# Will this change to a Trainium2 kernel pass its check?

The kernel runs 3 model parts in a row (opt350, modernb, gemma1b) on the 8 cores of one Trainium2 chip. It is written with Tile and Bass and kept as a source tree under src/, which a build step joins into one file. The check builds it, runs it in the instruction-level simulator with the race detector on, and compares the outputs with a reference. The source before the change passes.

## The change

~~~diff
--- a/src/gemma1b/layer.py
+++ b/src/gemma1b/layer.py
@@ -33,11 +33,11 @@
     g.w.update(cx.stream.run(plan.projections(cx, g, ("wq",)), after=[t.down_free], cond=cx.sp.pid == 0))
     values(cx, g, 1)
     g.w["wo"] = cx.stream.load(*plan.rows(cx, "w_o", g.wo[:]), after=[m.kv_used])
+EARLY, BEFORE_X2, BEHIND_X2 = (("wgate", 0, 6),), (("wgate", 6, 9), ("wup", 0, 9), ("wdown", 0, 4)), (("wdown", 4, 8),)
 def mlp_weights(cx, g, m):
-    plan.mlp_load(cx, g, (("wdown", 0, 4),), [m.q_used, m.heads_free])
-    plan.mlp_load(cx, g, LAST, [m.up_free], cx.sp.pid != 0)
-LAST = (("wgate", 0, 9), ("wup", 0, 9), ("wdown", 4, 8))
-BEFORE_X2, BEHIND_X2 = (("wgate", 0, 9), ("wup", 0, 4)), (("wup", 4, 9), ("wdown", 4, 8))
+    plan.mlp_load(cx, g, EARLY, [m.up_free], cx.sp.pid == 0)
+    plan.mlp_load(cx, g, (("wgate", 0, 9), ("wup", 0, 9)), [m.up_free], cx.sp.pid != 0)
+    plan.mlp_load(cx, g, (("wdown", 0, 8),), [m.picked], cx.sp.pid != 0)
 def small(cx, g):
     cache.clear_new(cx, g)
     g.weighted = factor_weights(cx, g)
@@ -46,7 +46,7 @@
     with section(cx, "gemma1b_tokens"):
         projected = project_tokens(cx, g, g.w, m.y1T, [m.picked])
         marks = heads(cx, g, m.y1T, projected)
-        plan.mlp_load(cx, g, BEFORE_X2, [marks[0], m.up_free], cx.sp.pid == 0)
+        plan.mlp_load(cx, g, BEFORE_X2, [marks[0]], cx.sp.pid == 0)
 def attention(cx, g):
     with section(cx, "gemma1b_attention"):
         load_table(cx, Exp)
--- a/src/gemma1b/plan.py
+++ b/src/gemma1b/plan.py
@@ -13,7 +13,7 @@
     view = lambda lo, n: cx.up[:, lo:lo + KT * n].rearrange("p (j c) -> p j c", j=KT)
     t.wk, t.wv, t.wq = view(0, E), view(KT * E, E), view(2 * KT * E, 1024)
     t.wo = m.place("g_wo", "west", 0, [128, 8, D])
-    t.wdown = m.place("g_wdown", "west", 18432, [108, 8, D])
+    t.wdown = m.place("g_wdown", "west", 27648, [108, 8, D])
     t.gain4 = m.place("g_gain4", "const", 2432, [128, OUT4])
     at = SMALL
     def small(name, shape, dtype=F32):
--- a/src/schedule.py
+++ b/src/schedule.py
@@ -26,8 +26,8 @@
     place_consts(cx)
     t, m, g = opt_plan.place(cx), modernb_plan.place(cx), gemma_plan.place(cx)
     y0_in = cx.mem.place("y0_in", "eastmid", 17408, [96, 4, 1024])
-    y0_in2 = cx.mem.place("y0_in2", "west", 43008, [96, 4, 1024])
-    y1_in = cx.mem.place("y1_in", "west", 36864, [96, 4, 768])
+    y0_in2 = cx.mem.place("y0_in2", "west", 18432, [96, 4, 1024])
+    y1_in = cx.mem.place("y1_in", "west", 46080, [96, 4, 768])
     cx.mem.expose(y0_in, y0_in2, y1_in)
     acc = cx.duos[3]
     flat = lambda x: x[:, :, :].rearrange("p a c -> p (a c)")
@@ -61,27 +61,27 @@
                      lambda: gemma.turn_norming(cx, g))
         gemma.first_values(cx, g)
         modernb.keys(cx, m, t.y0, t.y0_marks, lambda: opt.rest(cx, t))
-    with exchange.to_zero(cx, slots(y0_in, 48), [t.y0[0:48, :]], long=True):
-        modernb.queries(cx, m, lambda sent: gemma.attention_weights(cx, g, m, t, sent))
+    halves = [a + b for a, b in zip(slots(y0_in, 48), slots(y0_in2, 48))]
+    modernb.queries(cx, m, lambda sent: gemma.attention_weights(cx, g, m, t, sent))
+    with exchange.to_zero(cx, halves, [t.y0[0:48, :], t.y0[48:96, :]], long=True):
         modernb.windows(cx, m, acc)
     modernb.attention(cx, m, acc)
     with exchange.from_zero(cx, g.got[:], [g.pack[:, r, :] for r in range(8)]):
         modernb.feed(cx, m, acc, lambda: gemma.small(cx, g), lambda: gemma.mlp_weights(cx, g, m))
         gemma.tokens(cx, g, m)
-    with exchange.to_zero(cx, slots(y1_in, 48), [m.y1[:]], long=True):
-        modernb.out(cx, m, acc)
+    modernb.out(cx, m, acc)
     x2 = g.x2[:].rearrange("p j c -> p (j c)")
     with exchange.gather(cx, g.x2all[:].rearrange("p r j c -> p r (j c)"), x2, "R p c -> S p R c"):
         gemma.attention(cx, g)
-    with exchange.to_zero(cx, slots(y0_in2, 48), [t.y0[48:96, :]], long=True):
+    with exchange.to_zero(cx, slots(y1_in, 48), [m.y1[:]], long=True):
         pass
     store(cx, outs[0], t.y0, y0_in, 96, 0, 48)
+    store(cx, outs[0], t.y0, y0_in2, 96, 48, 96)
     store(cx, outs[1], m.y1, y1_in, 48, 0, 48)
     quarter = [slice(288 * q, 288 * q + 288) for q in range(4)]
     with exchange.to_zero(cx, [[g.parts[16 * r:16 * r + 16, cut] for cut in quarter] for r in range(1, 8)],
                           [g.part_out[32 * q:32 * q + 16, :] for q in range(4)], last=True):
         gemma.feed(cx, g)
-    store(cx, outs[0], t.y0, y0_in2, 96, 48, 96)
     gemma.last(cx, g)
     for q, cut in enumerate(quarter):
         (nc.sync, nc.scalar)[q % 2].dma_start(out=outs[2][:, cut], in_=g.y2[32 * q:32 * q + 16, :])
~~~

## Review

The change moves g_wdown, y0_in2 and y1_in inside the west area, reorders the MLP weight loads and merges two exchanges to core 0. This look opens src/schedule.py to see in which order the kernel runs its sections and where the three tiles are placed and exposed.

~~~text
$ cat -n src/schedule.py | sed -n '1,80p'
1	from src.common import exchange
2	from src.common.arena import F32
3	from src.common.consts import build_consts32, place_consts
4	from src.common.core import Core
5	from src.common.rings import Side
6	from src.common.section import section
7	from src.gemma1b import layer as gemma
8	from src.gemma1b import plan as gemma_plan
9	from src.modernb import layer as modernb
10	from src.modernb import plan as modernb_plan
11	from src.opt350 import layer as opt
12	from src.opt350 import plan as opt_plan
13	def slots(tile, rows):
14	    return [[tile[rows * (r // 4):rows * (r // 4) + rows, r % 4, :]] for r in range(7)]
15	def store(cx, out, own, tile, rows, lo, hi):
16	    nc, n = cx.nc, hi - lo
17	    nc.sync.dma_start(out=out[lo:hi, :], in_=own[lo:hi, :])
18	    theirs = out[rows:8 * rows, :].rearrange("(r p) f -> p r f", p=rows)[lo:hi]
19	    for at, first, ranks in ((0, 0, 4), (n, 4, 3)):
20	        nc.sync.dma_start(out=theirs[:, first:first + ranks], in_=tile[at:at + n, 0:ranks, :], cond=cx.sp.pid == 0)
21	def run(tc, ins, outs):
22	    nc = tc.nc
23	    cx = Core(tc, ins, outs)
24	    cx.side = Side(cx.duos[3])
25	    cx.stat = cx.mem.place("stat", "const", 7168, [128, 64], F32)
26	    place_consts(cx)
27	    t, m, g = opt_plan.place(cx), modernb_plan.place(cx), gemma_plan.place(cx)
28	    y0_in = cx.mem.place("y0_in", "eastmid", 17408, [96, 4, 1024])
29	    y0_in2 = cx.mem.place("y0_in2", "west", 43008, [96, 4, 1024])
30	    y1_in = cx.mem.place("y1_in", "west", 36864, [96, 4, 768])
31	    cx.mem.expose(y0_in, y0_in2, y1_in)
32	    acc = cx.duos[3]
33	    flat = lambda x: x[:, :, :].rearrange("p a c -> p (a c)")
34	    with exchange.alltoall(cx, t.heads[:], t.mixT[:], "R p (S c) -> S p R c"):
35	        with section(cx, "opt350_heads"):
36	            opt.begin(cx, t)
37	            modernb.begin(cx, m)
38	            gemma_plan.load_gain(cx, g)
39	            build_consts32(cx)
40	            opt.heads(cx, t)
41	    tokens = [[flat(t.x1P[:, d, 4 * h:4 * h + 4, :]) for d in range(3)] for h in (0, 1)]
42	    with exchange.four(cx, tokens[0] + tokens[1]) as peers:
43	        modernb.constants(cx, m, lambda: opt.open_project(cx, t), lambda: opt.spread_gains(cx, t), lambda sent: (
44	            modernb.weights(cx, m, 1, [sent])))
45	        opt.project(cx, t)
46	        for h in (0, 1):
47	            peers.send(tokens[h], [flat(t.x1T[:, 4 * h:4 * h + 4, :])] * 3, h == 1)
48	    with exchange.four(cx, [flat(x) for half in t.part_in for x in half]) as peers:
49	        opt.up_own(cx, t, lambda sent: (gemma.keys(cx, g, 0, [sent, t.east_free]), gemma.keys(cx, g, 1, [t.wo_free]),
50	                                        modernb.weights(cx, m, 2, [])))
51	        opt.peers(cx, t)
52	        peers.send([flat(x) for x in t.part_in[0]], [flat(x) for x in t.part_out[0]], False)
53	        opt.peers_rest(cx, t)
54	        peers.send([flat(x) for x in t.part_in[1]], [flat(x) for x in t.part_out[1]], True)
55	        modernb.slots(cx, m)
56	    pieces = lambda x: [flat(x[:, 6 * h:6 * h + 6, :]) for h in (0, 1)]
57	    links = {-2: ([flat(m.kv[0])], [flat(m.last)]), -1: (pieces(m.kv[1]), pieces(m.mine)),
58	             1: (pieces(m.kv[2]), pieces(m.mine)), 2: ([flat(m.kv[3])], [flat(m.first)])}
59	    with exchange.neighbours(cx, links):
60	        opt.down_own(cx, t, lambda sent: gemma.key_weights(cx, g, m, t, sent), lambda: gemma.turn_waiting(cx, g),
61	                     lambda: gemma.turn_norming(cx, g))
62	        gemma.first_values(cx, g)
63	        modernb.keys(cx, m, t.y0, t.y0_marks, lambda: opt.rest(cx, t))
64	    with exchange.to_zero(cx, slots(y0_in, 48), [t.y0[0:48, :]], long=True):
65	        modernb.queries(cx, m, lambda sent: gemma.attention_weights(cx, g, m, t, sent))
66	        modernb.windows(cx, m, acc)
67	    modernb.attention(cx, m, acc)
68	    with exchange.from_zero(cx, g.got[:], [g.pack[:, r, :] for r in range(8)]):
69	        modernb.feed(cx, m, acc, lambda: gemma.small(cx, g), lambda: gemma.mlp_weights(cx, g, m))
70	        gemma.tokens(cx, g, m)
71	    with exchange.to_zero(cx, slots(y1_in, 48), [m.y1[:]], long=True):
72	        modernb.out(cx, m, acc)
73	    x2 = g.x2[:].rearrange("p j c -> p (j c)")
74	    with exchange.gather(cx, g.x2all[:].rearrange("p r j c -> p r (j c)"), x2, "R p c -> S p R c"):
75	        gemma.attention(cx, g)
76	    with exchange.to_zero(cx, slots(y0_in2, 48), [t.y0[48:96, :]], long=True):
77	        pass
78	    store(cx, outs[0], t.y0, y0_in, 96, 0, 48)
79	    store(cx, outs[1], m.y1, y1_in, 48, 0, 48)
80	    quarter = [slice(288 * q, 288 * q + 288) for q in range(4)]
~~~

The order of sections is seen: lines 64 to 77 hold three exchange.to_zero blocks, and the three receive tiles are placed at lines 28 to 30. This look asks where src/gemma1b/plan.py places its tiles.

~~~text
$ cat -n src/gemma1b/plan.py | sed -n '1,80p'
1	from types import SimpleNamespace
2	from src.common.arena import F32
3	from src.gemma1b.config import BLK, D, E, HID, HID4, KT, OUT4, OWN, TOK
4	SMALL = 4608
5	def place(cx):
6	    m = cx.mem
7	    t = SimpleNamespace(w={}, turned_keys=0, keys_turned=[], staged={}, values=[])
8	    t.kT = m.place("g_kT", "east", 0, [128, OWN, 2, BLK, 128])
9	    t.kst = [m.place(f"g_kst{s}", "eastmid", 17408 + 8704 * s, [128, BLK, E]) for s in range(OWN)]
10	    t.v = m.place("g_v", "eastmid", 26112, [128, OWN, BLK + 1, E])
11	    t.wgate = m.place("g_wgate", "down", 0, [128, KT, HID])
12	    t.wup = m.place("g_wup", "down", 15552, [128, KT, HID])
13	    view = lambda lo, n: cx.up[:, lo:lo + KT * n].rearrange("p (j c) -> p j c", j=KT)
14	    t.wk, t.wv, t.wq = view(0, E), view(KT * E, E), view(2 * KT * E, 1024)
15	    t.wo = m.place("g_wo", "west", 0, [128, 8, D])
16	    t.wdown = m.place("g_wdown", "west", 18432, [108, 8, D])
17	    t.gain4 = m.place("g_gain4", "const", 2432, [128, OUT4])
18	    at = SMALL
19	    def small(name, shape, dtype=F32):
20	        nonlocal at
21	        size = (4 if dtype is F32 else 2)
22	        for n in shape[1:]:
23	            size *= n
24	        out = m.place(f"g_{name}", "act", at, shape, dtype)
25	        at += -(-size // 32) * 32
26	        return out
27	    bf = cx.ones.dtype
28	    t.pack = small("pack", [128, 8, 36], bf)
29	    t.got = small("got", [128, 36], bf)
30	    t.xq = small("xq", [128, KT, TOK], bf)
31	    t.xsq = small("xsq", [128, KT, TOK])
32	    t.xsum = small("xsum", [128, TOK])
33	    t.xsum6 = small("xsum6", [128, 6, TOK])
34	    t.part6 = small("part6", [128, 6, TOK])
35	    t.parts6 = small("parts6", [96, 3])
36	    t.ms6 = small("ms6", [96, 1])
37	    t.rstd6 = small("rstd6", [96, 1])
38	    t.diag6 = small("diag6", [96, 96])
39	    t.sq6 = small("sq6", [128, 6, 2, TOK])
40	    t.gain = small("gain", [128, 4, KT])
41	    t.gqk = small("gqk", [128, 5, 2])
42	    t.tail = small("tail", [1, 128], bf)
43	    t.x = small("x", [128, KT, OWN])
44	    t.xg1 = small("xg1", [128, KT, OWN])
45	    t.sq = small("sq", [128, KT, OWN])
46	    t.part2 = small("part2", [128, OWN], bf)
47	    t.ms2 = small("ms2", [128, OWN])
48	    t.rstd2 = small("rstd2", [128, OWN])
49	    t.vraw = small("vraw", [128, 2, TOK])
50	    t.qk = small("qk", [128, 5, 2, TOK])
51	    t.turn = small("turn", [128, 5, 2, TOK])
52	    t.turned = small("turned", [128, 5, 2, TOK])
53	    t.peak = small("peak", [128, 8])
54	    t.top = small("top", [8, 1])
55	    t.tops = small("tops", [8, OWN, BLK + 1, 4])
56	    t.pT = small("pT", [128, OWN, BLK + 1, 4], bf)
57	    t.sums = small("sums", [128, 8])
58	    t.rsum = small("rsum", [128, 8])
59	    t.mixT = small("mixT", [128, 8, OWN], bf)
60	    t.y = small("y", [128, KT, OWN])
61	    t.x2 = small("x2", [128, KT, OWN])
62	    t.x2all = small("x2all", [128, 8, KT, OWN])
63	    t.sq2 = small("sq2", [128, 8, KT, OWN])
64	    t.xg = small("xg", [128, KT, 32], bf)
65	    t.part4 = small("part4", [128, 32])
66	    t.high = small("high", [128, KT, 32], bf)
67	    t.low = small("low", [128, KT, 32], bf)
68	    t.ms4 = small("ms4", [128, 1])
69	    t.rstd4 = small("rstd4", [128, 1])
70	    t.sumsq = small("sumsq", [128, 1])
71	    t.gelu = small("gelu", [128, HID4], bf)
72	    t.hid = small("hid", [128, HID4], bf)
73	    t.hidT = small("hidT", [108, 2, 128], bf)
74	    t.part_out = small("part_out", [128, OUT4], bf)
75	    t.parts = small("parts", [128, D], bf)
76	    t.sum8 = small("sum8", [128, 32], bf)
77	    t.sum4 = small("sum4", [128, 32])
78	    t.squares = small("squares", [128, OUT4], bf)
79	    t.yg = small("yg", [128, OUT4])
80	    t.y2 = small("y2", [128, OUT4], bf)
~~~

g_wdown stands in west at 18432 and the change puts it at 27648; g_wgate and g_wup lie in down. This look opens the loader side of the change, src/gemma1b/layer.py, to see what BEFORE_X2 and BEHIND_X2 are handed to and which marks the old lists wait on.

~~~text
$ cat -n src/gemma1b/layer.py | sed -n '1,80p'
1	from concourse import mybir
2	from src.common.section import section
3	from src.common.ahead import load_table
4	from src.gemma1b import attention as att
5	from src.gemma1b import cache, plan
6	from src.gemma1b.finish import finish, residual
7	from src.gemma1b.heads import heads, new_value
8	from src.gemma1b.heads import project as project_tokens
9	from src.gemma1b.heads import weights as factor_weights
10	from src.gemma1b.mlp import down, hidden
11	from src.gemma1b.project import project
12	from src.modernb import plan as modernb_plan
13	Exp = mybir.ActivationFunctionType.Exp
14	Gelu = mybir.ActivationFunctionType.Gelu_apprx_tanh
15	def keys(cx, g, s, after):
16	    g.staged[s] = cx.stream.load(*plan.cache(cx, "k", s, g.kst[s][:]), after=after)
17	def values(cx, g, s, after=()):
18	    g.values.append(cx.stream.load(*plan.cache(cx, "v", s, g.v[:, s, 0:17, :]), after=after))
19	def turn_waiting(cx, g):
20	    cache.turn_keys(cx, g, cx.act, cx.dve)
21	def turn_norming(cx, g):
22	    for lanes in ((cx.act, cx.act), (cx.act, cx.act), (cx.act, cx.act), (cx.act,)):
23	        cache.turn_keys(cx, g, *lanes)
24	def key_weights(cx, g, m, t, sent):
25	    modernb_plan.load(cx, m, 3, [sent])
26	    g.w.update(cx.stream.run(plan.projections(cx, g, ("wk", "wv")), after=[t.up_free], cond=cx.sp.pid == 0))
27	def first_values(cx, g):
28	    with section(cx, "gemma1b_values"):
29	        cache.clear_values(cx, g)
30	        values(cx, g, 0, g.keys_turned)
31	def attention_weights(cx, g, m, t, sent):
32	    modernb_plan.load(cx, m, 4, [sent])
33	    g.w.update(cx.stream.run(plan.projections(cx, g, ("wq",)), after=[t.down_free], cond=cx.sp.pid == 0))
34	    values(cx, g, 1)
35	    g.w["wo"] = cx.stream.load(*plan.rows(cx, "w_o", g.wo[:]), after=[m.kv_used])
36	def mlp_weights(cx, g, m):
37	    plan.mlp_load(cx, g, (("wdown", 0, 4),), [m.q_used, m.heads_free])
38	    plan.mlp_load(cx, g, LAST, [m.up_free], cx.sp.pid != 0)
39	LAST = (("wgate", 0, 9), ("wup", 0, 9), ("wdown", 4, 8))
40	BEFORE_X2, BEHIND_X2 = (("wgate", 0, 9), ("wup", 0, 4)), (("wup", 4, 9), ("wdown", 4, 8))
41	def small(cx, g):
42	    cache.clear_new(cx, g)
43	    g.weighted = factor_weights(cx, g)
44	    cache.gains(cx, g)
45	def tokens(cx, g, m):
46	    with section(cx, "gemma1b_tokens"):
47	        projected = project_tokens(cx, g, g.w, m.y1T, [m.picked])
48	        marks = heads(cx, g, m.y1T, projected)
49	        plan.mlp_load(cx, g, BEFORE_X2, [marks[0], m.up_free], cx.sp.pid == 0)
50	def attention(cx, g):
51	    with section(cx, "gemma1b_attention"):
52	        load_table(cx, Exp)
53	        q = g.got[:, 0:16].rearrange("p (f h c) -> p f h c", f=2, h=4)
54	        k, v = (g.got[:, at:at + 4].rearrange("p (f c) -> p f c", f=2) for at in (16, 20))
55	        x = g.got[:, 24:36].rearrange("p (j c) -> p j c", j=6)
56	        cx.dve.tick(cx.dve.eng.tensor_copy(g.x[:, 0:6, :], x))
57	        cx.dve.tick(cx.dve.eng.tensor_copy(g.x[:, 6:9, :], x[:, 0:3, :]))
58	        r, duo, full = att.scores(cx, g, q, k, g.keys_turned)
59	        shifted = att.peak(cx, g, duo, full)
60	        value = new_value(cx, g, v, [])
61	        mix = att.weigh(cx, g, r, duo, shifted, [value, *g.values])
62	        load_table(cx, Gelu)
63	        plan.mlp_load(cx, g, BEHIND_X2, [project(cx, g, g.w, [mix])], cx.sp.pid == 0)
64	def feed(cx, g):
65	    with section(cx, "gemma1b_mlp"):
66	        down(cx, g, g.w, [hidden(cx, g, g.w)])
67	def last(cx, g):
68	    with section(cx, "gemma1b_residual"):
69	        rest = residual(cx, g)
70	    with section(cx, "gemma1b_finish"):
71	        finish(cx, g, rest)
~~~

layer.py line 37 loads wdown on each core behind m.q_used and m.heads_free. Hazards so far: west bytes shared with modernb tiles, lost waits for wdown and wgate, to_zero sources. Where do the modernb tiles lie?

~~~text
$ grep -rnE 'place\(|q_used|heads_free|up_free|picked|kv_used|down_free|expose|\.load\(' src/modernb
src/modernb/layer.py:12:    plan.load(cx, m, 0)
src/modernb/layer.py:14:    m.edge = cx.mem.place("m_edge", "act", 30 * 1024, [128, 512])
src/modernb/layer.py:31:    plan.load(cx, m, batch, after)
src/modernb/layer.py:38:        m.kv_used = qkv.keys_values(cx, m, m.w, [mark], [])
src/modernb/layer.py:42:        loads(m.q_used)
src/modernb/layer.py:59:        m.heads_free = add_heads(cx, m, m.w, acc, [mixT])
src/modernb/layer.py:60:        m.h2_mark = second_norm(cx, m, acc, m.heads_free)
src/modernb/layer.py:65:        m.up_free = cx.pe.last()
src/modernb/layer.py:66:        m.picked = mlp.down(cx, m, m.w, acc, hid)
src/modernb/mlp.py:41:    cx.act.see(t.picked)
src/modernb/plan.py:4:def place(cx):
src/modernb/plan.py:7:    t.wk = m.place("m_wk", "west", 0, [128, KT, D])
src/modernb/plan.py:8:    t.wv = m.place("m_wv", "west", 9216, [128, KT, D])
src/modernb/plan.py:9:    t.wq = m.place("m_wq", "west", 18432, [128, KT, D])
src/modernb/plan.py:10:    t.wo = m.place("m_wo", "west", 27648, [128, KT, D])
src/modernb/plan.py:11:    t.wdown = m.place("m_wdown", "west", 36864, [128, HT, D])
src/modernb/plan.py:12:    t.wgate = m.place("m_wgate", "down", 0, [128, KT, FF])
src/modernb/plan.py:13:    t.wup = m.place("m_wup", "down", 13824, [128, KT, FF])
src/modernb/plan.py:14:    t.mask = m.place("m_mask", "const", 7488, [128, WIN])
src/modernb/plan.py:15:    t.maskT = m.place("m_maskT", "const", 7840, [HALF, 2, OWN])
src/modernb/plan.py:16:    t.sel = m.place("m_sel", "const", 8032, [12, KT, HALF])
src/modernb/plan.py:17:    t.cosT = m.place("m_cosT", "const", 9088, [128, OWN], F32)
src/modernb/plan.py:18:    t.sinT = m.place("m_sinT", "const", 9280, [128, OWN], F32)
src/modernb/plan.py:19:    t.rot = m.place("m_rot", "const", 9472, [128, 128])
src/modernb/plan.py:20:    t.sign = m.place("m_sign", "const", 9728, [128, 1], F32)
src/modernb/plan.py:21:    t.kv = [m.place(f"m_kv{i}", "act", 17408 + 1280 * i, [128, 2 * KT, (EDGE, OWN, OWN, EDGE)[i]]) for i in range(4)]
src/modernb/plan.py:22:    t.first = m.place("m_first", "act", 15360, [128, 2 * KT, EDGE])
src/modernb/plan.py:23:    t.last = m.place("m_last", "act", 15872, [128, 2 * KT, EDGE])
src/modernb/plan.py:24:    t.h = m.place("m_h", "act", 0, [96, D])
src/modernb/plan.py:25:    t.hT = m.place("m_hT", "act", 1536, [128, KT, OWN])
src/modernb/plan.py:26:    t.kb = m.place("m_kb", "act", 2112, [128, KT, OWN])
src/modernb/plan.py:27:    t.k1 = m.place("m_k1", "act", 2688, [128, KT, OWN], F32)
src/modernb/plan.py:28:    t.k2 = m.place("m_k2", "act", 3840, [128, KT, OWN], F32)
src/modernb/plan.py:29:    t.qb = m.place("m_qb", "act", 4992, [128, KT, OWN])
src/modernb/plan.py:30:    t.q1 = m.place("m_q1", "act", 5568, [128, KT, OWN], F32)
src/modernb/plan.py:31:    t.q2 = m.place("m_q2", "act", 6720, [128, KT, OWN], F32)
src/modernb/plan.py:32:    t.mine = m.place("m_mine", "act", 7936, [128, 2 * KT, OWN])
src/modernb/plan.py:33:    t.qT = m.place("m_qT", "act", 9088, [128, KT, OWN])
src/modernb/plan.py:34:    t.win = m.place("m_win", "act", 9728, [128, 2 * KT, WIN])
src/modernb/plan.py:35:    t.turns = m.place("m_turns", "act", 35 * 1024, [OWN, 2, 4, 32])
(65 lines in all)
~~~

src/modernb/plan.py puts m_wq at west 18432, m_wo at 27648 and m_wdown at 36864, so the new g_wdown meets m_wo and m_wdown, y0_in2 meets m_wq, and y1_in meets the end of m_wdown. This look asks how to_zero sends, counts and waits with pairs of slots, and what long and last select.

~~~text
$ cat -n src/common/exchange.py | sed -n '76,140p'
76	def from_zero(cx, slot, sources):
77	    with cx.tc.collective(replica_groups=CHIP, shared_outs=[slot], sems=2, alternate_barrier_sems=True) as cc:
78	        yield
79	        cx.in_order()
80	        here, read = cc.sems
81	        for arm in cx.tc.SwitchCoreId(POOL, n=512):
82	            if arm.logical % 8 == 0:
83	                for r in (4, 1, 5, 2, 6, 3, 7, 0):
84	                    to, reach = rank_on_chip(arm, r)
85	                    mask = TO_ZERO if r >= 4 else 0xFFFF ^ TO_ZERO
86	                    assert mask & reach == mask
87	                    cc.remote_dma(slot, sources[r], remote_sem=here, pid=to.pnc, routing_id=to.rid, dma_engine_mask=mask,
88	                                  local_sem=read)
89	                cc.wait_inc(read, 8 * TO_ZERO.bit_count(), acquire_for_writing=sources, block_collective=True)
90	            else:
91	                cc.wait_entry_barrier(synchronizes=[slot])
92	        cc.wait_inc(here, TO_ZERO.bit_count(), acquire=[slot])
93	    cx.in_order()
94	@contextmanager
95	def to_zero(cx, slots, sources, long=False, last=False):
96	    every = [slot for theirs in slots for slot in theirs]
97	    count = len(sources) * TO_ZERO.bit_count()
98	    if long and cx.long is not None:
99	        cx.long[0].wait_entry_barrier(synchronizes=cx.long[1])
100	    with cx.tc.collective(replica_groups=CHIP, shared_outs=every, sems=2, alternate_barrier_sems=True,
101	                          stream="long" if long else None) as cc:
102	        cx.long = (cc, every) if long else cx.long
103	        yield
104	        cx.in_order()
105	        here, read = cc.sems
106	        for arm in cx.tc.SwitchCoreId(POOL, n=512):
107	            rank = arm.logical % 8
108	            if rank:
109	                to, mask = rank_on_chip(arm, 0)
110	                assert mask & TO_ZERO == TO_ZERO
111	                for slot, src in zip(slots[rank - 1], sources):
112	                    cc.remote_dma(slot, src, remote_sem=here, pid=to.pnc, routing_id=to.rid, dma_engine_mask=TO_ZERO,
113	                                  local_sem=read)
114	                cc.wait_inc(read, count, acquire_for_writing=sources, block_collective=not long)
115	            else:
116	                if last:
117	                    cc.wait_entry_barrier(synchronizes=every)
118	                    cx.long[0].wait_entry_barrier(synchronizes=cx.long[1])
119	                cc.wait_inc(here, 7 * count, acquire=every)
120	    cx.in_order()
~~~

Lines 95 to 120 show that to_zero enters a collective with shared_outs equal to every slot, then counts 8 per source, that is len(sources) times 8, and long blocks are chained through cx.long. This look asks how the memory arena is written: what place and expose record.

~~~text
$ grep -rnE '.*' src/common/arena.py
1:from concourse import mybir
2:BF = mybir.dt.bfloat16
3:F32 = mybir.dt.float32
4:SIZE = {BF: 2, F32: 4}
5:K = 1024
6:BASE = 16896
7:SPANS = {
8:    "const": (BASE, 10 * K),
9:    "east": (BASE + 10 * K, 30 * K),
10:    "mid": (BASE + 40 * K, 16 * K),
11:    "eastmid": (BASE + 10 * K, 46 * K),
12:    "up": (BASE + 56 * K, 32 * K),
13:    "down": (BASE + 88 * K, 32 * K),
14:    "west": (BASE + 120 * K, 51 * K),
15:    "act": (BASE + 171 * K, 36 * K),
16:}
17:class Arena:
18:    def __init__(self, nc):
19:        self.nc = nc
20:        self.placed, self.bytes, self.exposed = {}, {}, []
21:        self.duos = [nc.alloc_psum_tensor(f"duo{i}", [128, 1024], F32) for i in range(4)]
22:    def place(self, name, span, at, shape, dtype=BF):
23:        first, room = SPANS[span]
24:        size = SIZE[dtype]
25:        for n in shape[1:]:
26:            size *= n
27:        assert at % 32 == 0 and at + size <= room, (name, at, size, room)
28:        t = self.nc.alloc_sbuf_tensor_at(name, list(shape), dtype, offset=first + at)
29:        self.placed[name] = t
30:        self.bytes[t.name] = (first + at, first + at + size)
31:        return t
32:    def expose(self, *tensors):
33:        self.exposed += [self.bytes[t.name] for t in tensors]
34:    def private(self, t):
35:        if t.name not in self.bytes:
36:            return True
37:        lo, hi = self.bytes[t.name]
38:        return all(hi <= a or b <= lo for a, b in self.exposed)
39:    def tensors(self):
40:        return [*self.placed.values(), *self.duos]
~~~

Arena.place checks that the offset is a multiple of 32 and that the tile fits the room, west has 51 times 1024 bytes, which is 52224, and y1_in at 46080 plus 6144 ends there; private compares a tile with the exposed ranges, and m_wq at 18432 now overlaps y0_in2. This look asks what section.py's wrapper does on exit to a tile that is no longer private, such as m_wq.

~~~text
$ cat -n src/common/section.py | sed -n '1,40p'
1	from contextlib import contextmanager
2	def names_in(instructions):
3	    aps = [getattr(a, "bass_ap", None) for i in instructions for a in (*i.ins, *i.outs)]
4	    return {ap.tensor.name for ap in aps if ap is not None}
5	class Open:
6	    def __init__(self, cx, closer):
7	        self.cx, self.closer, self.done, self.count = cx, closer, {}, 0
8	    def close(self, tensors):
9	        self.closer.eng.wait_ge(*self.closer.last()).then_inc(self.cx.fin, 1)
10	        self.count += 1
11	        return self.set(self.count, tensors)
12	    def set(self, count, tensors):
13	        self.done[(self.cx.fin, count)] = [t[:] for t in tensors]
14	        return count
15	    def free(self, marks, *tensors):
16	        self.closer.see(*marks)
17	        self.close(tensors)
18	@contextmanager
19	def section(cx, name, closer=None, by_lanes=()):
20	    nc, closer = cx.nc, closer or cx.pool
21	    cx.in_order()
22	    before = {i.name for i in nc.all_instructions()}
23	    state = Open(cx, closer)
24	    with cx.tc.tile_critical(name=name, done=state.done):
25	        entered = state.close([])
26	        yield state
27	        for lane in cx.lanes:
28	            if lane is not closer and lane.n:
29	                closer.see(lane.last())
30	        seen = names_in(i for i in nc.all_instructions() if i.name not in before)
31	        early = {ap.tensor.name for aps in state.done.values() for ap in aps}
32	        late = [t for t in cx.mem.tensors() if t.name in seen - early]
33	        private = {t.name for t in late if cx.mem.private(t)} | {t.name for t in by_lanes}
34	        state.set(entered, [t for t in late if t.name in private])
35	        state.close([t for t in late if t.name not in private])
36	    cx.in_order()
~~~

section.py closes non-private tiles at the section's end and releases private ones at its start. This look opens src/modernb/layer.py: it must show in which order queries, windows, attention, feed and out run, since m_wq, m_wo and m_wdown sit under the new tiles.

~~~text
$ cat -n src/modernb/layer.py | sed -n '1,80p'
1	from concourse import mybir
2	from src.common.consts import N_FIRST, N_ROWS, turn_vectors
3	from src.common.section import section
4	from src.common.ahead import load_table
5	from src.modernb import bands, mlp, plan, qkv, scores, window
6	from src.modernb.enter import enter
7	from src.modernb.mix import mix
8	from src.modernb.probs import close_probs, open_probs
9	from src.modernb.project import add_heads, open_sum, second_norm
10	Gelu = mybir.ActivationFunctionType.Gelu_apprx_tanh
11	def begin(cx, m):
12	    plan.load(cx, m, 0)
13	    cx.read_pids(cx.sp)
14	    m.edge = cx.mem.place("m_edge", "act", 30 * 1024, [128, 512])
15	    m.tables = bands.load_turns(cx, m)
16	    m.built = bands.build(cx, m, m.edge)
17	    cx.dve.tick(cx.dve.eng.memset(m.v[:, :, :, 64:65], 1.0))
18	def constants(cx, m, first, then, loads):
19	    with section(cx, "modernb_constants", cx.sp):
20	        mark = first()
21	        r, duo = cx.ring.take(cx.pe)
22	        cx.ring.give(r, bands.finish(cx, m, m.edge, m.built, m.tables, duo))
23	        cx.marks["vcols"] = turn_vectors(cx, cx.later_vec, cx.side.take(cx.pe), N_FIRST, N_ROWS)
24	        cx.side.credit = [cx.marks["vcols"]]
25	        loads(mark)
26	        then()
27	def slots(cx, m):
28	    with section(cx, "modernb_slots"):
29	        bands.clear_slots(cx, m)
30	def weights(cx, m, batch, after):
31	    plan.load(cx, m, batch, after)
32	def keys(cx, m, y0, ready, meanwhile):
33	    with section(cx, "modernb_keys"):
34	        r, duo = cx.ring.take(cx.pe)
35	        mark = enter(cx, m, y0, ready, duo)
36	        cx.ring.give(r, mark, m.xT_mark)
37	        meanwhile()
38	        m.kv_used = qkv.keys_values(cx, m, m.w, [mark], [])
39	def queries(cx, m, loads):
40	    with section(cx, "modernb_queries"):
41	        m.q_mark = qkv.queries(cx, m, m.w)
42	        loads(m.q_used)
43	def windows(cx, m, acc):
44	    with section(cx, "modernb_windows"):
45	        m.pad = cx.pool.tick(cx.pool.eng.memset(m.pT[:, 1152:1216], 0.0))
46	        m.opened = scores.open_scores(cx, m, [])
47	        open_sum(cx, m, acc, [])
48	        m.kv_free = [window.cut(cx, cx.dve, m, 0, 6), window.cut(cx, cx.act, m, 6, 6)]
49	def attention(cx, m, acc):
50	    with section(cx, "modernb_attention"):
51	        scores.close_scores(cx, m, m.opened, [m.kv_free[0], m.q_mark])
52	        scores.lower(cx, m)
53	        v = window.values(cx, m, [m.kv_free[1]])
54	        probs = open_probs(cx, m, [])
55	        aug = scores.shift(cx, m)
56	        p = close_probs(cx, m, probs, aug)
57	        load_table(cx, Gelu)
58	        mixT = mix(cx, m, [*p, *v, m.pad])
59	        m.heads_free = add_heads(cx, m, m.w, acc, [mixT])
60	        m.h2_mark = second_norm(cx, m, acc, m.heads_free)
61	def feed(cx, m, acc, first, loads):
62	    with section(cx, "modernb_mlp"):
63	        first()
64	        hid = mlp.gate_up(cx, m, m.w, [m.h2_mark])
65	        m.up_free = cx.pe.last()
66	        m.picked = mlp.down(cx, m, m.w, acc, hid)
67	        loads()
68	def out(cx, m, acc):
69	    with section(cx, "modernb_out"):
70	        mlp.turn_out(cx, m, [mlp.keep(cx, m, acc)])
~~~

layer.py sets m.up_free at line 65 and m.picked at line 66, and calls loads after both at line 67. wdown now waits on m.picked on cores other than 0. This look asks which engine ends m.picked and which instructions read m_wdown in src/modernb/mlp.py.

~~~text
$ cat -n src/modernb/mlp.py | sed -n '1,60p'
1	from concourse import mybir
2	from src.common.matmul import standing
3	from src.modernb.config import HT, KT, OWN
4	from src.modernb.project import N
5	ALU = mybir.AluOpType
6	Gelu = mybir.ActivationFunctionType.Gelu_apprx_tanh
7	GROUPS = ((0, 5), (5, 9))
8	def gate_up(cx, t, w, ready):
9	    pe, act, dve, ring = cx.pe, cx.act, cx.dve, cx.ring
10	    pe.see(*ready)
11	    marks = []
12	    for lo, hi in GROUPS:
13	        r, duo = ring.take(pe)
14	        n = (hi - lo) * OWN
15	        full = []
16	        for b, name in ((0, "wgate"), (1, "wup")):
17	            pe.see(w[name])
18	            full.append(standing(cx, duo[:, b * 512:], getattr(t, name), t.h2T, hi - lo, OWN, first=lo))
19	        act.see(full[0])
20	        gelu = t.gelu[:, lo:hi, :].rearrange("p m c -> p (m c)")
21	        g = act.tick(act.eng.activation(gelu, duo[:, 0:n], Gelu))
22	        dve.see(full[1], g)
23	        hid = t.hidT[:, lo:hi, :].rearrange("p m c -> p (m c)")
24	        mark = dve.tick(dve.eng.tensor_tensor(hid, duo[:, 512:512 + n], gelu, ALU.mult))
25	        ring.give(r, g, mark)
26	        marks.append(mark)
27	    return marks
28	def down(cx, t, w, acc, ready):
29	    pe, dve = cx.pe, cx.dve
30	    for m in range(HT):
31	        if m in (0, 5):
32	            pe.see(w["wdown"], ready[m // 5])
33	        for c in range(KT):
34	            last = pe.eng.matmul(acc[:, c * OWN:(c + 1) * OWN], lhsT=t.wdown[:, m, c * 128:(c + 1) * 128],
35	                                 rhs=t.hidT[:, m, :], start=False, stop=m == HT - 1 and c == KT - 1, skip_group_check=True)
36	    full = pe.tick(last)
37	    y = acc[:, 0:N].rearrange("p (j c) -> p j c", j=KT)
38	    dve.see(full)
39	    return dve.tick(dve.eng.tensor_copy(t.y1T[:], y[:, :, 1:32:2]))
40	def keep(cx, t, acc):
41	    cx.act.see(t.picked)
42	    return cx.act.tick(cx.act.eng.copy(t.yT[:], acc[:, 0:N].rearrange("p (j c) -> p j c", j=KT)))
43	def turn_out(cx, t, ready):
44	    pe, dve, ring = cx.pe, cx.dve, cx.ring
45	    pe.see(*ready)
46	    r, duo = ring.take(pe)
47	    for j in range(KT):
48	        bank = (j >= 3) * 512 + (j % 3) * 128
49	        last = pe.eng.matmul(duo[0:OWN, bank:bank + 128], lhsT=t.yT[:, j, :], rhs=cx.ident[:], start=j % 3 == 0, stop=j % 3 == 2)
50	    dve.see(pe.tick(last))
51	    src = duo[0:OWN, :].rearrange("p (b c) -> p b c", b=2)[:, :, 0:384]
52	    mark = dve.tick(dve.eng.tensor_copy(t.y1[:].rearrange("p (b c) -> p b c", b=2), src))
53	    ring.give(r, mark)
~~~

m.picked is the DVE mark of mlp.py line 39 behind the PE mark full of line 36, so each matmul of m_wdown precedes it. This look asks where m.y1 lies, since it is now sent after gemma.attention, and what batches 3 and 4 load.

~~~text
$ cat -n src/modernb/plan.py | sed -n '36,75p'
36	    t.v = m.place("m_v", "act", 31 * 1024, [HALF, 2, 12, 65])
37	    t.pT = m.place("m_pT", "act", 22528, [HALF, 12 * 96 + 64])
38	    t.mix = m.place("m_mix", "act", 24960, [128, KT, 64])
39	    t.mixT = m.place("m_mixT", "act", 25728, [128, KT, OWN])
40	    t.neg = m.place("m_neg", "act", 14080, [128, KT], F32)
41	    t.shift = m.place("m_shift", "act", 14112, [128, KT, 2])
42	    t.aug = m.place("m_aug", "act", 14144, [12, 128])
43	    t.rsum = m.place("m_rsum", "act", 14080, [128, KT], F32)
44	    t.xT = m.place("m_xT", "act", 26752, [128, KT, OWN])
45	    t.c = m.place("m_c", "act", 25216, [128, KT, OWN], F32)
46	    t.cg = m.place("m_cg", "act", 3840, [128, KT, OWN], F32)
47	    t.vb = m.place("m_vb", "act", 2112, [128, KT, OWN])
48	    t.sqb = m.place("m_sqb", "act", 2688, [128, KT, OWN])
49	    t.ms = m.place("m_ms", "act", 27328, [OWN, 1], F32)
50	    t.rstd = m.place("m_rstd", "act", 27360, [OWN, 1], F32)
51	    t.diag = m.place("m_diag", "act", 27392, [OWN, OWN], F32)
52	    t.h2T = m.place("m_h2T", "act", 28576, [128, KT, OWN])
53	    t.gelu = m.place("m_gelu", "act", 27712, [128, HT, OWN])
54	    t.hidT = m.place("m_hidT", "act", 0, [128, HT, OWN])
55	    t.y1 = m.place("m_y1", "act", 1024, [OWN, D])
56	    t.y1T = m.place("m_y1T", "act", 2560, [128, KT, 16])
57	    t.yT = m.place("m_yT", "act", 29152, [128, KT, OWN])
58	    m.expose(*t.kv, t.first, t.last, t.mine, t.y1)
59	    return t
60	BATCHES = ((("wk", 0, 3),), (("wk", 3, 6), ("wv", 0, 6), ("wq", 0, 6)), (("wgate", 0, 6),),
61	           (("wo", 0, 6), ("wup", 0, 6)), (("wdown", 0, 9),))
62	def load(cx, t, batch, after=()):
63	    for name, lo, hi in BATCHES[batch]:
64	        src = cx.ins[f"modernb_w_{name[1:]}"][:, :].rearrange("(j p) n -> p j n", p=128)
65	        t.w[name] = t.w.get(name, []) + cx.stream.load(getattr(t, name)[:, lo:hi, :], src[:, lo:hi, :], after)
66	        after = ()
~~~

m_y1 lies in act at 1024 to 2560 and is exposed, below the gemma small tiles that start at 4608; m_wq comes in batch 1 and m_wdown in batch 4. BEFORE_X2 now waits on marks[0] of gemma.heads, where it also named m.up_free, and it carries wdown parts over m_wo. This look asks what src/gemma1b/heads.py returns as marks[0] and whether project sees m.picked.

~~~text
$ cat -n src/gemma1b/heads.py | sed -n '1,80p'
1	from concourse import mybir
2	from src.common.consts import column
3	from src.common.matmul import standing
4	from src.gemma1b.config import BLK, D, E, EPS, KT, OWN, TOK
5	ALU = mybir.AluOpType
6	X = mybir.AxisListType.X
7	Square = mybir.ActivationFunctionType.Square
8	N = 6 * TOK
9	def weights(cx, t):
10	    pool = cx.pool
11	    for i, (v, qk) in enumerate(((0.0, 1.0 / E), (1.0 / D, EPS / D), (EPS, EPS * EPS))):
12	        pool.do(pool.eng.memset(t.parts6[0:N, i:i + 1], qk))
13	        pool.do(pool.eng.memset(t.parts6[0:TOK, i:i + 1], v))
14	    return pool.last()
15	def project(cx, t, w, y1T, ready):
16	    pe, dve, ring = cx.pe, cx.dve, cx.ring
17	    dve.see(*ready)
18	    gain = lambda lo, hi: t.gain[:, 0, lo:hi].unsqueeze(2).to_broadcast([128, hi - lo, TOK])
19	    dve.tick(dve.eng.tensor_tensor(t.xq[:, 0:6, :], y1T[:], gain(0, 6), ALU.mult))
20	    pe.see(dve.tick(dve.eng.tensor_tensor(t.xq[:, 6:9, :], y1T[:, 0:3, :], gain(6, 9), ALU.mult)))
21	    r, duo = ring.take(pe)
22	    col = 0
23	    for name, tiles in (("wv", 2), ("wq", 8), ("wk", 2)):
24	        pe.see(w[name])
25	        full = standing(cx, duo[:, col:], getattr(t, name), t.xq, tiles, TOK)
26	        col += tiles * TOK
27	    dve.tick(dve.eng.tensor_tensor(t.xsq[:, 0:6, :], y1T[:], y1T[:], ALU.mult))
28	    dve.do(dve.eng.tensor_tensor(t.xsq[:, 6:9, :], y1T[:, 0:3, :], y1T[:, 0:3, :], ALU.mult))
29	    dve.do(dve.eng.tensor_reduce(t.xsum[:], t.xsq[:].rearrange("p j c -> p c j"), X, ALU.add))
30	    summed = dve.tick(dve.eng.tensor_copy(t.xsum6[:], t.xsum[:].unsqueeze(1).to_broadcast([128, 6, TOK])))
31	    return r, duo, full, summed
32	def heads(cx, t, y1T, projected):
33	    pe, act, dve, pool, ring = cx.pe, cx.act, cx.dve, cx.pool, cx.ring
34	    r, duo, full, summed = projected
35	    raw = duo[:, 0:2 * N].rearrange("p (h f c) -> p h f c", h=6, f=2)
36	    act.see(full)
37	    squared = act.tick(act.eng.activation(t.sq6[:], raw, Square))
38	    by_core = lambda x: x.rearrange("p a (r c) -> p a r c", r=8)
39	    x = t.pack[:, :, 24:36].rearrange("p r (j c) -> p j r c", j=6)
40	    read = act.tick(act.eng.copy(t.vraw[:], raw[:, 0]))
41	    copied = act.tick(act.eng.copy(x, by_core(y1T[:])))
42	    dve.see(squared)
43	    part = dve.tick(dve.eng.tensor_reduce(t.part6[:], t.sq6[:].rearrange("p h f c -> p h c f"), X, ALU.add))
44	    dve.see(read)
45	    qk = raw[:, 1:6]
46	    gain = t.gqk[:].unsqueeze(3).to_broadcast([128, 5, 2, TOK])
47	    dve.do(dve.eng.tensor_tensor(t.qk[:], qk, gain, ALU.mult))
48	    s, cells = ring.take(pe)
49	    pe.see(summed)
50	    pe.eng.matmul(cells[0:N, 0:1], lhsT=t.xsum6[:].rearrange("p h c -> p (h c)"), rhs=cx.ones32[:, 0:1], start=True, stop=True)
51	    pe.see(part)
52	    sums = pe.tick(pe.eng.matmul(cells[0:N, 1:2], lhsT=t.part6[:].rearrange("p h c -> p (h c)"), rhs=cx.ones32[:, 0:1],
53	                                 start=True, stop=True, skip_group_check=True))
54	    dve.see(sums, t.weighted)
55	    dve.do(dve.eng.tensor_scalar(t.ms6[:], cells[0:N, 0:1], t.parts6[0:N, 1:2], t.parts6[0:N, 2:3], op0=ALU.mult, op1=ALU.add))
56	    pool.see(dve.tick(dve.eng.tensor_scalar(t.ms6[:], cells[0:N, 1:2], t.parts6[0:N, 0:1], t.ms6[:], op0=ALU.mult, op1=ALU.add)))
57	    factor = pool.tick(pool.eng.tensor_tensor(t.rstd6[:], t.ms6[:], cx.mhalf[0:N, 0:1], ALU.pow))
58	    dve.do(dve.eng.tensor_scalar_mul(t.turn[:], t.qk[:], column(cx, "gemma1b_sin")))
59	    cos = column(cx, "gemma1b_cos")
60	    dve.tick(dve.eng.scalar_tensor_tensor(t.turned[:, :, 0, :], t.qk[:, :, 0, :], cos, t.turn[:, :, 1, :],
61	                                          op0=ALU.mult, op1=ALU.subtract))
62	    dve.tick(dve.eng.scalar_tensor_tensor(t.turned[:, :, 1, :], t.qk[:, :, 1, :], cos, t.turn[:, :, 0, :],
63	                                          op0=ALU.mult, op1=ALU.add))
64	    dve.see(factor)
65	    pe.see(dve.tick(dve.eng.tensor_scalar_mul(t.diag6[:], cx.ident32[0:N, 0:N], t.rstd6[:, 0:1])))
66	    dve.see(pe.tick(pe.eng.matmul(cells[:, 512:512 + N], lhsT=cx.ones32[0:N, :], rhs=t.diag6[:], start=True, stop=True)))
67	    wide = by_core(cells[:, 512:512 + N].rearrange("p (h c) -> p h c", h=6))
68	    for f in (0, 1):
69	        out = t.pack[:, :, 8 * f:8 * f + 8].rearrange("p r (h c) -> p h r c", h=4)
70	        dve.tick(dve.eng.tensor_tensor(out, by_core(t.turned[:, 0:4, f, :]), wide[:, 1:5], ALU.mult))
71	    last = []
72	    dve.see(copied)
73	    for at, src, h in ((16, t.turned[:, 4, :, :], 5), (20, t.vraw, 0)):
74	        out = t.pack[:, :, at:at + 4].rearrange("p r (f c) -> p f r c", f=2)
75	        factor = wide[:, h].unsqueeze(1).to_broadcast([128, 2, 8, OWN])
76	        last.append(dve.tick(dve.eng.tensor_tensor(out, by_core(src[:]), factor, ALU.mult)))
77	    ring.give(r, last[1], copied)
78	    ring.give(s, last[1])
79	    return last[1], copied
80	def new_value(cx, t, v, ready):
~~~

marks[0] is the DVE tick of heads.py line 76, behind dve.see(m.picked) in project line 17. This look opens the reader side of m_wq, src/modernb/qkv.py, since y0_in2 now lands on its bytes: it asks which PE tick follows the last read of m_wq and what q_used is.

~~~text
$ cat -n src/modernb/qkv.py | sed -n '1,60p'
1	from concourse import mybir
2	from src.common.matmul import standing
3	from src.modernb.config import EDGE, KT, OWN
4	ALU = mybir.AluOpType
5	N = KT * OWN
6	def project(cx, w, hT, bank, ready):
7	    cx.pe.see(*ready)
8	    return standing(cx, bank, w, hT, KT, OWN)
9	def turn_by_position(cx, t, out, raw, a, b, bank, rot_bank, full, ready):
10	    pe, act, dve = cx.pe, cx.act, cx.dve
11	    act.see(full)
12	    rounded = act.tick(act.eng.copy(raw[:].rearrange("p j c -> p (j c)"), bank))
13	    pe.see(rounded)
14	    swapped = pe.tick(pe.eng.matmul(rot_bank, lhsT=t.rot[:], rhs=raw[:].rearrange("p j c -> p (j c)"), start=True, stop=True))
15	    wide = lambda table: table[:].unsqueeze(1).to_broadcast([128, KT, OWN])
16	    shape = lambda x: x.rearrange("p (j c) -> p j c", j=KT)
17	    dve.see(rounded, *ready)
18	    dve.tick(dve.eng.tensor_tensor(a[:], shape(bank), wide(t.cosT), ALU.mult))
19	    dve.see(swapped)
20	    both = dve.do(dve.eng.tensor_tensor(b[:], shape(rot_bank), wide(t.sinT), ALU.mult))
21	    return both, dve.tick(dve.eng.tensor_tensor(out, a[:], b[:], ALU.add))
22	def keys_values(cx, t, w, ready, tables):
23	    ring, pe, act = cx.ring, cx.pe, cx.act
24	    r, duo = ring.take(pe)
25	    k = project(cx, t.wk, t.hT, duo[:, 0:N], [w["wk"], *ready])
26	    s, duo2 = ring.take(pe)
27	    pe.see(w["wv"])
28	    standing(cx, duo2, t.wv, t.hT, 4, OWN)
29	    read, turned = turn_by_position(cx, t, t.mine[:, 0:KT, :], t.kb, t.k1, t.k2, duo[:, 0:N], duo[:, 512:512 + N], k, tables)
30	    used = standing(cx, duo2[:, 4 * OWN:], t.wv, t.hT, 2, OWN, first=4)
31	    act.see(used)
32	    copied = act.tick(act.eng.copy(t.mine[:, KT:2 * KT, :], duo2[:, 0:N].rearrange("p (j c) -> p j c", j=KT)))
33	    ring.give(r, read)
34	    ring.give(s, copied)
35	    for lane, mark, tiles in ((cx.dve, turned, slice(0, KT)), (act, copied, slice(KT, 2 * KT))):
36	        lane.see(mark)
37	        copy = lane.eng.copy if lane is act else lane.eng.tensor_copy
38	        lane.tick(copy(t.first[:, tiles, :], t.mine[:, tiles, 0:EDGE]))
39	        lane.tick(copy(t.last[:, tiles, :], t.mine[:, tiles, OWN - EDGE:OWN]))
40	    return used
41	def queries(cx, t, w):
42	    ring, pe = cx.ring, cx.pe
43	    r, duo = ring.take(pe)
44	    q = project(cx, t.wq, t.hT, duo[:, 0:N], [w["wq"]])
45	    read, turned = turn_by_position(cx, t, t.qT[:], t.qb, t.q1, t.q2, duo[:, 0:N], duo[:, 512:512 + N], q, [])
46	    ring.give(r, read)
47	    t.q_used = q
48	    return turned
~~~

qkv.py line 44 is the one m_wq read seen, its mark q precedes the end of modernb_queries. West bytes: g_wdown 27648 to 46080, y0_in2 18432 to 26624, y1_in 46080 to 52224, g_wo below 18432. Does the changed kernel keep these orders when it runs?

## Verdict

1. The change moves g_wdown, y0_in2 and y1_in in west, regroups MLP loads, and makes three long exchanges two.
2. Bytes: g_wo ends at 18432, y0_in2 takes 18432 to 26624, g_wdown 27648 to 46080, y1_in 46080 to 52224, the end of west (arena.py 14). These do not overlap.
3. y0_in2 over m_wq: qkv.py 44 reads m_wq in modernb_queries. m_wq now overlaps the exposed y0_in2, so section.py 27 to 35 closes it on Pool at that section's end, and the exchange now opens after it.
4. g_wdown over m_wo and m_wdown: q_used and heads_free guarded the first part, up_free the second on cores other than 0. Now m.picked does, a DVE mark behind the PE tick of mlp.py 36, later on PE than add_heads. Core 0 uses marks[0], a DVE tick behind dve.see(picked), heads.py 17 and 76; that also covers the dropped up_free.
5. y1_in over m_wdown: exposed, closed at the end of modernb_mlp, before that exchange.
6. Source of the later send: m_y1 at act 1024 to 2560 lies below the gemma tiles at 4608.
7. Counts: to_zero scales with len(sources).

Forecast: passes.

## The check

~~~text
tile_stack_opt350_modernb_gemma1b.py: 49 modules, 2208 lines
Relative error of output 0 in the simulator: 3.932e-03
Relative error of output 1 in the simulator: 6.187e-03
Relative error of output 2 in the simulator: 8.826e-03
1 passed
~~~

## What the pass rests on

The check answered that the changed kernel passes, with the three outputs within 0.9 percent. The safety of g_wdown in its new place rests most on m.picked for the cores other than 0. Does the check report a fault once that load waits on m.up_free, which precedes the m_wdown matmuls?

On cores other than 0 the wait for m.picked keeps the g_wdown load behind mlp.down. That function's matmuls read m_wdown from west 36864, and rows 4 to 8 of g_wdown now start there. m.up_free is taken at modernb/layer.py line 65, before mlp.down, so it covers m_wo but not m_wdown. Both accesses lie in the section modernb_mlp, where manual marks order them. With m.up_free, the DMA write and the PE reads likely have no order, and the race detector should report them.

~~~diff
--- a/src/gemma1b/layer.py
+++ b/src/gemma1b/layer.py
@@ -37,7 +37,7 @@
 def mlp_weights(cx, g, m):
     plan.mlp_load(cx, g, EARLY, [m.up_free], cx.sp.pid == 0)
     plan.mlp_load(cx, g, (("wgate", 0, 9), ("wup", 0, 9)), [m.up_free], cx.sp.pid != 0)
-    plan.mlp_load(cx, g, (("wdown", 0, 8),), [m.picked], cx.sp.pid != 0)
+    plan.mlp_load(cx, g, (("wdown", 0, 8),), [m.up_free], cx.sp.pid != 0)
 def small(cx, g):
     cache.clear_new(cx, g)
     g.weighted = factor_weights(cx, g)
~~~

The build should pass and the run should end with a data race, a RaceCondition between the g_wdown DMA write and a PE matmul reading m_wdown, likely on one or more cores other than core 0.

~~~text
tile_stack_opt350_modernb_gemma1b.py: 49 modules, 2208 lines
E   concourse.bass_interp.WorkerRaceCondition: Worker process crashed during simulation: 2 (exit code 1), 3 (exit code 1), 4 (exit code 1), 5 (exit code 1), 6 (exit code 1), 7 (exit code 1), 8 (exit code 1)
E   Worker 2 raised bass_rust.RaceCondition: Single-core race (core 1)
E   WRITE(timed_kernel/g_wdown_207) without proper synchronization with prior op READ(timed_kernel/m_wdown_150) which is PE instruction #1096, but this WRITE is only synchronized with PE instructions through #1095. The current op is SDMA packets on HWDGE queue of SP (qSPDynamicHW) engines 0,1,2,3,4,5,6,7,8,9,10,11 (#70 on engine 0).
E   Prior Instruction I-9376 :  PE Matmult wait:S[dve]>=125 out=[dt.float32@duo3_set:[[1024, 128], [1, 48]]] in=[dt.bfloat16@timed_kernel/m_hidT_196_set:[[432, 128], [1, 48]], dt.bfloat16@timed_kernel/m_wdown_150_set:[[6912, 128], [1, 128]]] start_tensor_calc=False stop_tensor_calc=False tile_size=(128, 128) tile_position=(0, 0)  layer=timed_kernel
E   Current Instruction I-9453 :  SP DMACopy out=[dt.bfloat16@timed_kernel/g_wdown_207_set+2304:[[9216, 108], [1152, 3], [1, 1152]], R64[SP_bcreg0_lo:SP_bcreg0_hi]] in=[dt.bfloat16@gemma1b_w_down_set:R[SP_tmp_21126][[1152, 108], [124416, 3], [1, 1152]], R64[SP_bcreg0_lo:SP_bcreg0_hi]] queue=qSPDynamicHW mode=Copy oob_is_err=False cce_op=AluOpType.bypass single_packet=False ant_dge_precooked=True  update:S[stream15]+=16 layer=timed_kernel
E   Prior READ AP: PhysicalAccessPattern(ap=[[6912, 128], [1, 128]], offset=0, dtype=dt.bfloat16, dynamic_ap_info=None, memref='timed_kernel/m_wdown_150', memsetref='timed_kernel/m_wdown_150_set', shape_register=None, bass_ap=None)
E   Current WRITE AP: PhysicalAccessPattern(ap=[[9216, 108], [1152, 3], [1, 1152]], offset=2304, dtype=dt.bfloat16, dynamic_ap_info=None, memref='timed_kernel/g_wdown_207', memsetref='timed_kernel/g_wdown_207_set', shape_register=None, bass_ap=None)
E   Shadow view of prior READ:1681
E   Shadow view of current WRITE:1842
E   Prior Instruction Traceback:
E     File "test_sim_stack_opt350_modernb_gemma1b.py", line 1161, in test_tile_stack_opt350_modernb_gemma1b
E       _rtest()
E     File "test_sim_stack_opt350_modernb_gemma1b.py", line 867, in test_tile_stack_opt350_modernb_gemma1b
E       _ret = tile_stack_opt350_modernb_gemma1b_kernel(tc, ins, outs)
E     File "src/main.py:8, in tile_stack_opt350_modernb_gemma1b_kernel
E       schedule__run(tc, ins, outs)
E     File "src/schedule.py:70, in schedule__run
E       modernb_layer__feed(cx, m, acc, lambda: gemma1b_layer__small(cx, g), lambda: gemma1b_layer__mlp_weights(cx, g, m))
E     File "src/modernb/layer.py:66, in modernb_layer__feed
E       m.picked = modernb_mlp__down(cx, m, m.w, acc, hid)
E     File "src/modernb/mlp.py:34, in modernb_mlp__down
E       last = pe.eng.matmul(acc[:, c * modernb_config__OWN:(c + 1) * modernb_config__OWN], lhsT=t.wdown[:, m, c * 128:(c + 1) * 128],
E   Current Instruction Traceback:
E     File "test_sim_stack_opt350_modernb_gemma1b.py", line 1161, in test_tile_stack_opt350_modernb_gemma1b
E       _rtest()
E     File "test_sim_stack_opt350_modernb_gemma1b.py", line 867, in test_tile_stack_opt350_modernb_gemma1b
E       _ret = tile_stack_opt350_modernb_gemma1b_kernel(tc, ins, outs)
E     File "src/main.py:8, in tile_stack_opt350_modernb_gemma1b_kernel
E       schedule__run(tc, ins, outs)
E     File "src/schedule.py:70, in schedule__run
E       modernb_layer__feed(cx, m, acc, lambda: gemma1b_layer__small(cx, g), lambda: gemma1b_layer__mlp_weights(cx, g, m))
E     File "src/modernb/layer.py:67, in modernb_layer__feed
E       loads()
E     File "src/schedule.py:70, in <lambda>
E       modernb_layer__feed(cx, m, acc, lambda: gemma1b_layer__small(cx, g), lambda: gemma1b_layer__mlp_weights(cx, g, m))
E     File "src/gemma1b/layer.py:40, in gemma1b_layer__mlp_weights
E       gemma1b_plan__mlp_load(cx, g, (("wdown", 0, 8),), [m.up_free], cx.sp.pid != 0)
E     File "src/gemma1b/plan.py:99, in gemma1b_plan__mlp_load
E       t.w[name] = t.w.get(name, []) + cx.stream.load(tile[:, lo:hi, :], src[:, lo:hi, :], after, cond)
E     File "src/common/stream.py:25, in load
...
E     File "src/common/stream.py:33, in piece
E       self.lane.eng.dma_start(out=dst, in_=src, cond=cond, max_dma_last_dim=common_stream__RUN).then_inc(sem, 16)
E   caused by RuntimeError: in instruction I-9453: OpDebugInfo(OpDebugInfoData { op_name: None, tensorizer_id: None, filename: Some("tile_stack_opt350_modernb_gemma1b.py"), lineno: Some(243), bass_funcname: Some("common_stream__Stream.piece"), kernel_name: Some("test_tile_stack_opt350_modernb_gemma1b:timed_kernel"), 
E   (The other workers' errors are in this exception's `raised`, and on stderr.)
1 failed
~~~

## Why

On cores other than 0, g_wdown (west 27648 to 46080) now overwrites m_wo and the first part of m_wdown, and its load on SP waits for m.picked. That mark, in src/modernb/mlp.py, is a DVE tick behind the PE tick of the last matmul reading m_wdown; this version passed. With m.up_free, taken before the m_wdown matmuls, worker 2 (core 1) raised RaceCondition: the g_wdown write was ordered with PE only through instruction 1095, while instruction 1096 read m_wdown. The runs do not isolate core 0's marks[0], the new places of y0_in2 and y1_in, or the merged exchange. In the versions shown, the g_wdown load held where its waits covered the last matmuls reading the tiles beneath, and failed where it overwrote m_wdown behind a mark taken before that tile's matmuls.

Read before the verdict: src/schedule.py:1-80, src/gemma1b/plan.py:1-80, src/gemma1b/layer.py:1-80, src/common/exchange.py:76-140, src/common/section.py:1-40, src/modernb/layer.py:1-80, src/modernb/mlp.py:1-60, src/modernb/plan.py:36-75, src/gemma1b/heads.py:1-80, src/modernb/qkv.py:1-60.
